# Will this change to a Trainium2 kernel pass its check?

The kernel runs 4 model parts in a row (aimv2, gmlpb, mamba370, rnnt) on the 8 cores of one Trainium2 chip. It is written with Tile and Bass and kept as a source tree under src/, which a build step joins into one file. The check builds it, runs it in the instruction-level simulator with the race detector on, and compares the outputs with a reference. The source before the change passes.

## The change

~~~diff
--- a/src/aimv2/config.py
+++ b/src/aimv2/config.py
@@ -1,12 +1,11 @@
 from src.common.tokens import A, B, C
 T, D, DK = 1280, 1024, 8
 HEADS, E = 8, 128
-HID, HT, TP = 2816, 22, 352
+HID, HT, TP = 2816, 11, 352
 SCALE = 0.088388348
 CHUNKS = [(0, 512), (512, 512), (1024, 256)]
 TILES = T // 128
 PARTS = {"ab": (A + B, range(0, 6)), "c": (C, range(6, 10))}
 TP_TILES = [(0, 128), (128, 128), (256, 96)]
-GROUP = 2
-LOADS = [(0, 4), (4, 4), (8, 4), (12, 4), (16, 4), (20, 2)]
+LOADS = [(0, 4), (4, 4), (8, 3)]
 
--- a/src/aimv2/mlp.py
+++ b/src/aimv2/mlp.py
@@ -1,7 +1,10 @@
-from src.aimv2.config import DK, GROUP, HT, LOADS
+from concourse import bass
+from src.aimv2.config import DK, HT, LOADS
 from src.common.env import ACT, ALU
+from src.common.sends import swap
 from src.common.tables import EXP_TANH, LOG_EXP, use
 N = 96
+COLS = 128 * HT
 def silu_times(env, out, tmp, gate, up):
     nc = env.nc
     nc.scalar.activation(out=tmp, in_=gate, func=ACT.Tanh, scale=0.5)
@@ -11,46 +14,53 @@
     def __init__(self, env):
         self.env, self.w, self.down = env, [], {}
     def load_up(self, first, last):
-        env = self.env
-        src = [env.ins[f"aimv2_w_{n}"].rearrange("(k p) h -> p k h", p=128) for n in ("gate", "up")]
+        env, at = self.env, (self.env.pid % 2) * COLS
+        src = [env.ins[f"aimv2_w_{n}"] for n in ("gate", "up")]
         for i in range(first, last):
             m0, n = LOADS[i]
             w = env.tile(f"w_gu{i}")
             for j in range(2):
-                env.stream.load(w[:, j], src[j][:, :, 128 * m0 : 128 * (m0 + n)])
+                env.stream.load(w[:, j], src[j][:, bass.ds(at + 128 * m0, 128 * n)].rearrange("(k p) h -> p k h", p=128))
             self.w += [(w, m) for m in range(n)]
     def load_down(self, half):
-        w = self.down[half] = self.env.tile(f"w_dn{half}")
-        src = self.env.ins["aimv2_w_down"].rearrange("(h p) d -> p h d", p=128)
-        for h0 in range(0, HT, 11):
-            self.env.stream.load(w[:, h0 : h0 + 11, :], src[:, h0 : h0 + 11, 512 * half : 512 * half + 512])
+        w, at = self.env.tile(f"w_dn{half}"), (self.env.pid % 2) * COLS
+        src = self.env.ins["aimv2_w_down"][bass.ds(at, COLS), 512 * half : 512 * half + 512]
+        self.env.stream.load(w[:], src.rearrange("(h p) d -> p h d", p=128))
+        self.down[half] = w
     def run(self, h2, x2):
-        env, nc, banks = self.env, self.env.nc, self.env.banks([0, 1, 2])
+        env, nc, banks = self.env, self.env.nc, self.env.banks([0, 1])
         self.hid, self.y0T, self.x2 = env.tile("hid_ab"), env.tile("y0T_ab"), x2
         use(env, EXP_TANH)
-        for m0 in range(0, HT, GROUP):
-            ps = banks.tile([128, 2, GROUP, N])
+        for m, (w, i) in enumerate(self.w):
+            ps = banks.tile([128, 2, 2, N])
             for j in range(2):
-                for i in range(GROUP):
-                    w, m = self.w[m0 + i]
-                    for k in range(DK):
-                        nc.tensor.matmul(ps[:, j, i, :], w[:, j, k, 128 * m : 128 * m + 128], h2[:, k, :], start=k == 0, stop=k == DK - 1)
-            env.background("c", 0 if m0 == 0 else 2 if m0 + GROUP == HT else 1)
+                for k in range(DK):
+                    nc.tensor.matmul(ps[:, j], w[:, j, k, 128 * i : 128 * i + 128], h2[:, :, k, :], start=k == 0, stop=k == DK - 1)
+            env.background("c", 0 if m == 0 else 2 if m + 1 == HT else 1)
             env.background("g", 1)
-            silu_times(env, self.hid[:, m0 : m0 + GROUP, :], env.tile("act_ab")[:], ps[:, 0], ps[:, 1])
+            silu_times(env, self.hid[:, m], env.tile("act_ab")[:], ps[:, 0], ps[:, 1])
         use(env, LOG_EXP)
         env.background.finish("g")
-        for _ in self.project(0, 3):
+        for _ in self.project(0, (2, 3)):
             pass
         return self.y0T
-    def project(self, half, bank):
-        nc, acc = self.env.nc, self.env.bank(bank, [128, 4, N])
+    def project(self, half, banks):
+        env, nc = self.env, self.env.nc
+        accs = [env.bank(b, [128, 2, 2, N]) for b in banks]
         for m in range(HT):
             for d in range(4):
-                nc.tensor.matmul(acc[:, d, :], self.down[half][:, m, 128 * d : 128 * d + 128], self.hid[:, m, :], start=m == 0 and d == 0, stop=m == HT - 1 and d == 3)
+                nc.tensor.matmul(accs[d // 2][:, d % 2], self.down[half][:, m, 128 * d : 128 * d + 128], self.hid[:, m], start=m == 0 and d % 2 == 0, stop=m == HT - 1 and d % 2 == 1)
             if m == HT // 2:
                 yield
-        cut = slice(4 * half, 4 * half + 4)
-        nc.vector.tensor_tensor(out=self.y0T[:, cut], in0=acc[:], in1=self.x2[:, cut], op=ALU.add)
+        mine, theirs, got = (env.tile(f"{n}{half}") for n in ("part_own", "part_peer", "part_got"))
+        for j, acc in enumerate(accs):
+            cut = slice(2 * j, 2 * j + 2)
+            (nc.scalar.copy if j else nc.vector.tensor_copy)(out=theirs[:, cut], in_=acc[:, :, 1])
+        swap(env, got[:], theirs[:])
+        for j, acc in enumerate(accs):
+            cut, at = slice(2 * j, 2 * j + 2), 4 * half + 2 * j
+            nc.vector.tensor_tensor(out=mine[:, cut], in0=acc[:, :, 0], in1=self.x2[:, at : at + 2], op=ALU.add)
+        yield
+        self.last = nc.vector.tensor_tensor(out=self.y0T[:, 4 * half : 4 * half + 4], in0=mine[:], in1=got[:], op=ALU.add)
         yield
 
--- a/src/aimv2/oproj.py
+++ b/src/aimv2/oproj.py
@@ -19,8 +19,9 @@
     for d in range(DK):
         nc.tensor.matmul(total[:], env.consts.ones[:], sq[:, d, :], start=d == 0, stop=d == DK - 1)
     rsqrt(env, rs[:], total[:], 1.0 / D)
+    own = h2[:, 0] if part == "ab" else h2[:]
     for j in range(2):
         cut = slice(half * j, half * j + half)
-        nc.vector.tensor_tensor(out=h2[:, cut], in0=xg[:, cut], in1=rs[:].unsqueeze(1).to_broadcast([128, half, n]), op=ALU.mult)
+        nc.vector.tensor_tensor(out=own[:, cut], in0=xg[:, cut], in1=rs[:].unsqueeze(1).to_broadcast([128, half, n]), op=ALU.mult)
     return x2, h2, first
 
--- a/src/aimv2/plan.py
+++ b/src/aimv2/plan.py
@@ -11,17 +11,17 @@
         "x_rs": Buf([128, 2], F32, "start", "a_norm", 4),
         "hT": Buf([128, DK, T], BF16, "a_norm", "a_att"),
         "w_qkv": Buf([128, 3, DK, E], BF16, "start", "a_att"),
-        "qT": Buf([128, T], BF16, "a_qkv", "g_in"),
-        "kT": Buf([128, T], BF16, "a_qkv", "g_in"),
-        "v": Buf([128, TILES, E], BF16, "a_qkv", "g_in"),
-        "att_p": Buf([128, T], BF16, "a_att", "g_in", 2),
-        "att_pt": Buf([128, TILES, 128], BF16, "a_att", "g_in", 2),
-        "att_s": Buf([128, 4], F32, "a_att", "g_in", 4),
-        "att_o": Buf([128, E], BF16, "a_att", "g_in", 2),
+        "qT": Buf([128, T], BF16, "a_qkv", "a_mlp"),
+        "kT": Buf([128, T], BF16, "a_qkv", "a_mlp"),
+        "v": Buf([128, TILES, E], BF16, "a_qkv", "a_mlp"),
+        "att_p": Buf([128, T], BF16, "a_att", "a_mlp", 2),
+        "att_pt": Buf([128, TILES, 128], BF16, "a_att", "a_mlp", 2),
+        "att_s": Buf([128, 4], F32, "a_att", "a_mlp", 4),
+        "att_o": Buf([128, E], BF16, "a_att", "a_mlp", 2),
         "w_o": Buf([128, HEADS, 1024], BF16, "a_norm", "g_spat"),
-        "w_dn0": Buf([128, HT, 512], BF16, "a_qkv", "a_mlp"),
+        "w_dn0": Buf([128, HT, 512], BF16, "a_norm", "a_mlp"),
         "w_dn1": Buf([128, HT, 512], BF16, "m_out", "end"),
-        "hid_ab": Buf([128, HT, 96], BF16, "a_mlp", "end"),
+        "hid_ab": Buf([128, HT, 2, 96], BF16, "a_mlp", "end"),
         "act_ab": Buf([128, 2, 96], F32, "a_mlp", "a_mlp", 3),
         "w_guC": Buf([128, 2, DK, 352], BF16, "g_in", "r_mlp"),
         "w_dnC": Buf([128, 3, 1024], BF16, "g_in", "end"),
@@ -33,7 +33,7 @@
     }
     for i, (_, n) in enumerate(LOADS):
         b[f"w_gu{i}"] = Buf([128, 2, DK, 128 * n], BF16, "a_norm", "a_mlp")
-    for part, att, o, up, end in (("ab", "a_att", "a_oproj", "a_mlp", "end"), ("c", "a_att", "g_in", "m_in", "end")):
+    for part, att, o, up, end in (("ab", "a_att", "a_oproj", "a_mlp", "end"), ("c", "a_att", "a_mlp", "m_in", "end")):
         n = PARTS[part][0]
         b |= {
             f"x_own_{part}": Buf([n, 1024], BF16, "a_norm", "a_att"),
@@ -44,10 +44,14 @@
             f"xg_{part}": Buf([128, DK, n], BF16, o, up),
             f"sq_{part}": Buf([128, DK, n], BF16, o, up),
             f"rs_{part}": Buf([128, n], F32, o, up),
-            f"h2_{part}": Buf([128, DK, n], BF16, o, up),
+            f"h2_{part}": Buf([128, 2, DK, n] if part == "ab" else [128, DK, n], BF16, "start" if part == "ab" else o, up),
             f"y0T_{part}": Buf([128, DK, n], BF16, "a_mlp" if part == "ab" else "r_rec", end),
         }
         for half in range(2):
+            if part == "ab":
+                born, dies = ("a_mlp", "g_in") if half == 0 else ("m_out", "end")
+                b |= {f"part_own{half}": Buf([128, 4, 96], F32, born, dies), f"part_peer{half}": Buf([128, 4, 96], F32, born, dies)}
+                b[f"part_got{half}"] = Buf([128, 4, 96], F32, "start" if half == 0 else born, dies)
             b[f"y0_{part}{half}"] = Buf([n, 512], BF16, "g_in" if part == "ab" else "r_in", "end")
-    return b | vectors.bufs("aimv2", 8, "start", "a_att", "g_in")
+    return b | vectors.bufs("aimv2", 8, "start", "a_att", "a_mlp")
 
--- a/src/aimv2/stages.py
+++ b/src/aimv2/stages.py
@@ -7,12 +7,13 @@
 from src.aimv2.oproj import oproj
 from src.aimv2.qkv import Qkv
 from src.common.exchange import exchange
+from src.common.sends import swap
 from src.common.vectors import Vectors
 class Aimv2:
     def __init__(self, env):
         self.env, ins = env, env.ins
         self.vec = Vectors(env, "aimv2", [("g_m", ins["aimv2_g_m"], 128)])
-        self.qkv, self.mlp = Qkv(env), Mlp(env)
+        self.qkv, self.mlp, self.tp = Qkv(env), Mlp(env), MlpTp(env)
     def attend(self, load_pos):
         env, qkv = self.env, self.qkv
         norm = NormIn(env, qkv)
@@ -24,13 +25,13 @@
         env.load_pid()
         own = {"ab": own_x(env, "ab")}
         self.vec.load()
-        self.mlp.load_up(0, 1)
+        self.mlp.load_up(0, 2)
         self.w_o, self.got, self.mix = env.tile("w_o"), env.tile("got_ab"), {p: env.tile(f"mix_{p}") for p in PARTS}
         env.stream.load(self.w_o[:], env.ins["aimv2_w_o"].rearrange("(k p) d -> p k d", p=128))
         own["c"] = own_x(env, "c")
-        self.mlp.load_up(1, 4)
         load_pos()
-        self.mlp.load_up(4, 5)
+        self.mlp.load_up(2, 3)
+        self.mlp.load_down(0)
         self.xT = {}
         norm.run(lambda: self.xT.update(ab=own_xT(env, "ab", own["ab"], 0)))
         for n in pipelined(env, qkv, [(self.mix["ab"], i) for i in range(6)] + [(self.mix["c"], i) for i in (6, 7)]):
@@ -42,6 +43,7 @@
         env = self.env
         self.x2, self.h2, first = oproj(env, "ab", self.w_o, self.got, self.xT["ab"], self.vec, [0, 1], 2)
         env.stream.hold(first)
+        swap(env, self.h2[:, 1], self.h2[:, 0])
         env.background.add("c", in_background(env, self.qkv, self.mix["c"], (8, 9)))
         env.background.add("c", self.rest_of_c())
     def feed_forward(self):
@@ -54,14 +56,13 @@
         env = self.env
         send(env, "ab", env.y0_rows, 0)
         yield
-        yield from self.mlp.project(1, 7)
+        yield from self.mlp.project(1, (6, 7))
         send(env, "ab", rows(env, "ab", env.y0T, 1, 7), 1)
         yield
     def rest_of_c(self):
         env, got = self.env, self.env.tile("got_c")
         exchange(env, [(got[:], self.mix["c"][:])], True, rearrange="R p S k -> S p R k")
         yield
-        self.tp = MlpTp(env)
         x2, h2, _ = oproj(env, "c", self.w_o, got, self.xT["c"], self.vec, [4, 5], 6)
         yield
         yield from self.tp.run(x2, h2)
--- a/src/common/sends.py
+++ b/src/common/sends.py
@@ -8,6 +8,12 @@
 def route(core):
     peer = get_cc_xor_peer_info(core, core % CORES)
     return peer.peer_pid, peer.peer_routing_id, peer.peer_dma_mask
+def swap(env, dst, src):
+    with env.tc.collective(replica_groups=GROUP, shared_outs=[dst], sems=1, stream=fresh_stream(env)) as cc:
+        for arm in env.tc.SwitchCoreId([POOL], n=ARMS):
+            peer = get_cc_xor_peer_info(arm.logical, 1)
+            cc.remote_dma(dst, src, remote_sem=cc.sems[0], pid=peer.peer_pid, routing_id=peer.peer_routing_id, dma_engine_mask=peer.peer_dma_mask)
+        cc.wait_inc(cc.sems[0], get_cc_xor_peer_info(0, 1).peer_dma_mask.bit_count(), acquire=[dst])
 class Outbox:
     def __init__(self, env, index):
         self.env, self.out = env, env.outs[index]
--- a/src/gmlpb/plan.py
+++ b/src/gmlpb/plan.py
@@ -6,11 +6,11 @@
         "g_wp": Buf([128, TILES, T], BF16, "a_norm", "a_oproj"),
         "long_row": Buf([128, HALF], BF16, "start", "r_in"),
         "short_row": Buf([128, T], BF16, "start", "g_out"),
-        "g_w_in": Buf([128, 2, DK, HALF], BF16, "g_in", "g_in"),
+        "g_w_in": Buf([128, 2, DK, HALF], BF16, "a_oproj", "g_in"),
         "g_w_posT": Buf([N, 8, T], BF16, "g_in", "g_spat"),
         "g_wpT": Buf([128, TILES, T], BF16, "a_oproj", "g_in"),
         "g_gain": Buf([N, 2, HALF], BF16, "a_mlp", "g_in"),
-        "g_w_out": Buf([P, CT, D], BF16, "g_in", "g_out"),
+        "g_w_out": Buf([P, CT, D], BF16, "a_oproj", "g_out"),
         "g_ln_c": Buf([128, DK, N], BF16, "g_in", "g_in"),
         "g_ln_sq": Buf([128, DK, N], BF16, "g_in", "g_in"),
         "g_ln_rs": Buf([128, N], F32, "g_in", "g_in"),
--- a/src/schedule.py
+++ b/src/schedule.py
@@ -28,40 +28,39 @@
             aimv2, gmlpb, mamba, rnnt = Aimv2(env), Gmlpb(env), Mamba(env), Rnnt(env)
             aimv2.attend(gmlpb.prm.load_pos)
             aimv2.cross()
-            aimv2.mlp.load_up(5, 6)
             gmlpb.prm.load()
-            aimv2.mlp.load_down(0)
+            gmlpb.prm.load_in()
+            gmlpb.prm.load_out()
             stores = list(gmlpb.prm.turn_pos(range(4), (4, 5, 6, 7)))
             for keep in stores + list(gmlpb.prm.turn_pos((4, 5), (4, 5))):
                 keep()
+            gmlpb.prm.sort_pos()
             gmlpb.prm.vec.turn(6)
             bg.add("g", gmlpb.prm.gains(3))
             aimv2.feed_forward()
-            gmlpb.prm.load_in()
-            gmlpb.prm.load_out()
-            gmlpb.prm.sort_pos()
+            aimv2.tp.load()
             mamba.prm.load()
             gmlpb.norm()
-            aimv2.tp.load()
             warm(env, 4, 0)
             gmlpb.project(aimv2.first_rows)
             bg.add("m", mamba.prm.prepare())
             bg("m", 5)
-            mamba.prm.load_out(0, 6)
             gmlpb.spatial()
             bg("c", 3)
             gmlpb.finish()
-            mamba.prm.load_out(6, 12)
+            mamba.prm.load_out(0, 8)
             bg.finish("m")
             mamba.enter()
-            for _ in mamba.prm.prepare_out(0, 12):
+            for _ in mamba.prm.prepare_out(0, 8):
                 pass
             bg("c", 6)
             mamba.scan()
             gmlpb.emit()
             bg("rest", 1)
-            mamba.prm.load_out(12, 16)
+            mamba.prm.load_out(8, 16)
             rnnt.prm.load()
+            for _ in mamba.prm.prepare_out(8, 12):
+                pass
             for _ in mamba.prm.prepare_out(12, 16):
                 pass
             bg("c", 3)
~~~

## Review

The diff adds swap in src/common/sends.py, adds pid-based slices to Mlp.load_up, and changes lifetimes in plan.py. Where in src/ are pid, load_pid, fresh_stream, collective and stream.hold used?

~~~text
$ grep -rnE '\bpid\b|load_pid|fresh_stream|collective\(|stream\.hold|class |GROUP|wait_inc|critical|\.banks?\(' src
src/aimv2/stages.py:11:class Aimv2:
src/aimv2/stages.py:24:        env.load_pid()
src/aimv2/stages.py:44:        env.stream.hold(first)
src/aimv2/config.py:10:GROUP = 2
src/aimv2/norm_in.py:10:class NormIn:
src/aimv2/norm_in.py:12:        self.env, self.qkv, self.banks = env, qkv, env.banks([0, 1])
src/aimv2/norm_in.py:67:    xo, x, pid = env.tile(f"x_own_{part}"), env.ins["aimv2_x"], env.pid
src/aimv2/norm_in.py:69:        env.stream.load(xo[at : at + n, :], x[bass.ds(pid * n + base, n), :])
src/aimv2/norm_in.py:73:    ps = env.bank(bank, [128, DK, rows], BF16)
src/aimv2/mlp.py:1:from src.aimv2.config import DK, GROUP, HT, LOADS
src/aimv2/mlp.py:10:class Mlp:
src/aimv2/mlp.py:28:        env, nc, banks = self.env, self.env.nc, self.env.banks([0, 1, 2])
src/aimv2/mlp.py:31:        for m0 in range(0, HT, GROUP):
src/aimv2/mlp.py:32:            ps = banks.tile([128, 2, GROUP, N])
src/aimv2/mlp.py:34:                for i in range(GROUP):
src/aimv2/mlp.py:38:            env.background("c", 0 if m0 == 0 else 2 if m0 + GROUP == HT else 1)
src/aimv2/mlp.py:40:            silu_times(env, self.hid[:, m0 : m0 + GROUP, :], env.tile("act_ab")[:], ps[:, 0], ps[:, 1])
src/aimv2/mlp.py:47:        nc, acc = self.env.nc, self.env.bank(bank, [128, 4, N])
src/aimv2/mlp_tp.py:7:class MlpTp:
src/aimv2/mlp_tp.py:14:            env.stream.load(self.w[:, j], ins[f"aimv2_w_{key}"][:, bass.ds(env.pid * TP, TP)].rearrange("(k p) h -> p k h", p=128))
src/aimv2/mlp_tp.py:16:            env.stream.load(self.w_dn[:n, m, :], ins["aimv2_w_down"][bass.ds(env.pid * TP + h0, n), :])
src/aimv2/mlp_tp.py:25:            ps = [env.bank(b, [128, CORES, C]) for b in (4, 5)]
src/aimv2/mlp_tp.py:33:        banks, part = env.banks([4, 5]), env.tile("part_c")
src/aimv2/mlp_tp.py:43:        ps = env.bank(4, [128, DK, C])
src/aimv2/attention.py:10:class Block:
src/aimv2/attention.py:16:        self.s, st = env.bank(self.s_bank, [128, 1536]), env.tile("att_s")
src/aimv2/attention.py:26:        nc, self.ps = self.env.nc, [self.env.bank(b, [128, 8, 128], BF16) for b in self.t_banks]
src/aimv2/qkv.py:3:class Qkv:
src/aimv2/qkv.py:8:        self.banks = env.banks([2, 3, 4, 5])
src/aimv2/qkv.py:29:        nc, ps = self.env.nc, self.env.bank(bank, [128, 4, E])
src/aimv2/qkv.py:48:        self.banks = self.env.banks([7, 6])
src/aimv2/emit.py:6:    ps, y = env.bank(bank, [n, 4, 128], BF16), env.tile(f"y0_{part}{half}")
src/aimv2/oproj.py:7:    total, half, first = env.bank(rms_bank, [128, n]), DK // 2, None
src/aimv2/oproj.py:9:        ps, cut = env.bank(banks[j], [128, half, n]), slice(half * j, half * j + half)
src/common/sends.py:4:from src.common.exchange import GROUP, fresh_stream
src/common/sends.py:11:class Outbox:
src/common/sends.py:18:        with env.tc.collective(replica_groups=GROUP, shared_outs=[box[:, :]], sems=1, stream=fresh_stream(env)) as cc:
src/common/sends.py:26:                    cc.wait_inc(sem, total, acquire=[box[:, :]])
src/common/sends.py:28:                    pid, rid, mask = route(arm.logical)
src/common/sends.py:30:                        cc.remote_dma(view(box, rank), rows, remote_sem=sem, pid=pid, routing_id=rid, dma_engine_mask=mask)
(102 lines in all)
~~~

The grep showed pid used in norm_in.py and mlp_tp.py as a slice base, load_pid called at stages.py:24, and Outbox using collective with fresh_stream from exchange.py. It did not show where the memory of a Buf is placed. What does the folder src/common contain in its Python files about tiles and streams?

~~~text
$ grep -rnE '^class |^    def |^def |PHASES|SBUF|phase' src/common
src/common/tokens.py:5:def seq_views(send):
src/common/tokens.py:7:def by_owner(nat, view):
src/common/tokens.py:11:def seq_parts(rows):
src/common/sends.py:8:def route(core):
src/common/sends.py:11:class Outbox:
src/common/sends.py:12:    def __init__(self, env, index):
src/common/sends.py:16:    def send(self, parts):
src/common/sends.py:31:    def store(self, views):
src/common/warm.py:1:def warm(env, n, bank=7):
src/common/arena.py:7:class Buf:
src/common/arena.py:14:    def bytes(self):
src/common/arena.py:17:def first_fit(bufs, stages, key):
src/common/arena.py:29:def place(bufs, stages):
src/common/arena.py:34:    assert top <= LIMIT, f"SBUF plan needs {top} of {LIMIT} bytes"
src/common/arena.py:36:class Arena:
src/common/arena.py:37:    def __init__(self, env, stages, bufs):
src/common/arena.py:40:    def tile(self, name, shape=None):
src/common/arena.py:45:    def bank(self, i, shape, dtype=F32):
src/common/arena.py:48:class Banks:
src/common/arena.py:49:    def __init__(self, arena, banks):
src/common/arena.py:51:    def tile(self, shape, dtype=F32):
src/common/stream.py:3:class Stream:
src/common/stream.py:4:    def __init__(self, env):
src/common/stream.py:6:    def load(self, dst, src):
src/common/stream.py:11:    def hold(self, after):
src/common/tables.py:3:def use(env, name):
src/common/rows.py:1:def add_row(env, out, tile, cut, j=0, **flags):
src/common/rows.py:3:def broadcast(env, out, tile, cut, j, bank):
src/common/consts.py:14:class Consts:
src/common/consts.py:15:    def __init__(self, env):
src/common/vectors.py:2:def bufs(name, n, born, turned, dies):
src/common/vectors.py:4:def clear_rows(env, names):
src/common/vectors.py:8:class Vectors:
src/common/vectors.py:9:    def __init__(self, env, name, parts):
src/common/vectors.py:16:    def load(self):
src/common/vectors.py:20:    def turn(self, bank):
src/common/vectors.py:24:    def col(self, key, i=0, rows=128):
src/common/env.py:5:class Env:
src/common/env.py:6:    def __init__(self, tc, ins, outs, stages, bufs):
src/common/env.py:9:    def __enter__(self):
(56 lines in all)
~~~

The grep placed Buf, first_fit, place and Arena in src/common/arena.py from line 7 on. How does first_fit decide which tiles may share bytes?

~~~text
$ cat -n src/common/arena.py | sed -n '1,60p'
1	from dataclasses import dataclass
2	from math import prod
3	from concourse import mybir
4	BF16, F32 = mybir.dt.bfloat16, mybir.dt.float32
5	LIMIT, BANK = 207 * 1024, 2048
6	@dataclass
7	class Buf:
8	    shape: list
9	    dtype: object
10	    born: str
11	    dies: str
12	    slots: int = 1
13	    @property
14	    def bytes(self):
15	        size = prod(self.shape[1:]) * (2 if self.dtype == BF16 else 4)
16	        return (size + 31) // 32 * 32 * self.slots
17	def first_fit(bufs, stages, key):
18	    at, done = {}, []
19	    for name, b in sorted(bufs.items(), key=key):
20	        lo, hi = stages.index(b.born), stages.index(b.dies)
21	        assert lo <= hi, name
22	        off = 0
23	        for o, size, l, h in sorted(done):
24	            if l <= hi and lo <= h and o < off + b.bytes and off < o + size:
25	                off = o + size
26	        at[name] = off
27	        done.append((off, b.bytes, lo, hi))
28	    return max(o + s for o, s, _, _ in done), at
29	def place(bufs, stages):
30	    span = lambda b: stages.index(b.dies) - stages.index(b.born) + 1
31	    keys = [lambda kv: (-kv[1].bytes, kv[0]), lambda kv: (-kv[1].bytes * span(kv[1]), kv[0]), lambda kv: (-span(kv[1]), -kv[1].bytes, kv[0])]
32	    keys += [lambda kv: (kv[1].bytes < 4096, -span(kv[1]), -kv[1].bytes, kv[0]), lambda kv: (kv[1].bytes < 8192, stages.index(kv[1].born), -kv[1].bytes, kv[0])]
33	    top, at = min((first_fit(bufs, stages, k) for k in keys), key=lambda r: r[0])
34	    assert top <= LIMIT, f"SBUF plan needs {top} of {LIMIT} bytes"
35	    return at
36	class Arena:
37	    def __init__(self, env, stages, bufs):
38	        self.bufs, self.at, self.count = bufs, place(bufs, stages), {}
39	        self.sbuf, self.psum = env.pool("arena"), env.psum_pool("banks")
40	    def tile(self, name, shape=None):
41	        b, n = self.bufs[name], self.count.get(name, 0)
42	        self.count[name] = n + 1
43	        off = self.at[name] + b.bytes // b.slots * (n % b.slots)
44	        return self.sbuf.tile(list(shape or b.shape), b.dtype, offset=off, name=f"{name}_{n}")
45	    def bank(self, i, shape, dtype=F32):
46	        n = self.count[i] = self.count.get(i, 0) + 1
47	        return self.psum.tile(list(shape), dtype, offset=BANK * i, name=f"bank{i}_{n}")
48	class Banks:
49	    def __init__(self, arena, banks):
50	        self.arena, self.banks, self.n = arena, list(banks), 0
51	    def tile(self, shape, dtype=F32):
52	        self.n += 1
53	        return self.arena.bank(self.banks[(self.n - 1) % len(self.banks)], shape, dtype)
~~~

Arena places names by stage lifetimes with five sort keys, so each changed lifetime can move each offset; two names whose stages do not meet may share bytes. Following the plan.py hunk: which lifetimes do the other tiles of aimv2 have?

~~~text
$ cat -n src/aimv2/plan.py | sed -n '1,56p'
1	from src.aimv2.config import DK, E, HEADS, HT, LOADS, PARTS, T, TILES
2	from src.common import vectors
3	from src.common.arena import BF16, F32, Buf
4	def bufs():
5	    b = {
6	        "x": Buf([128, 1024], BF16, "start", "a_norm", 10),
7	        "xn": Buf([128, 1024], BF16, "a_norm", "a_norm", 4),
8	        "x_sq": Buf([128, 1024], BF16, "a_norm", "a_norm", 2),
9	        "g_a16": Buf([128, DK], BF16, "start", "a_norm"),
10	        "g_a": Buf([128, DK], F32, "start", "a_norm"),
11	        "x_rs": Buf([128, 2], F32, "start", "a_norm", 4),
12	        "hT": Buf([128, DK, T], BF16, "a_norm", "a_att"),
13	        "w_qkv": Buf([128, 3, DK, E], BF16, "start", "a_att"),
14	        "qT": Buf([128, T], BF16, "a_qkv", "g_in"),
15	        "kT": Buf([128, T], BF16, "a_qkv", "g_in"),
16	        "v": Buf([128, TILES, E], BF16, "a_qkv", "g_in"),
17	        "att_p": Buf([128, T], BF16, "a_att", "g_in", 2),
18	        "att_pt": Buf([128, TILES, 128], BF16, "a_att", "g_in", 2),
19	        "att_s": Buf([128, 4], F32, "a_att", "g_in", 4),
20	        "att_o": Buf([128, E], BF16, "a_att", "g_in", 2),
21	        "w_o": Buf([128, HEADS, 1024], BF16, "a_norm", "g_spat"),
22	        "w_dn0": Buf([128, HT, 512], BF16, "a_qkv", "a_mlp"),
23	        "w_dn1": Buf([128, HT, 512], BF16, "m_out", "end"),
24	        "hid_ab": Buf([128, HT, 96], BF16, "a_mlp", "end"),
25	        "act_ab": Buf([128, 2, 96], F32, "a_mlp", "a_mlp", 3),
26	        "w_guC": Buf([128, 2, DK, 352], BF16, "g_in", "r_mlp"),
27	        "w_dnC": Buf([128, 3, 1024], BF16, "g_in", "end"),
28	        "h2_c_all": Buf([128, DK, 512], BF16, "g_in", "r_mlp"),
29	        "act_c": Buf([128, 512], F32, "g_out", "end", 2),
30	        "hid_c": Buf([128, 3, 512], BF16, "g_out", "end"),
31	        "part_c": Buf([128, 8, DK, 64], BF16, "m_out", "end"),
32	        "sums_c": Buf([128, 8, DK, 64], BF16, "r_rec", "end"),
33	    }
34	    for i, (_, n) in enumerate(LOADS):
35	        b[f"w_gu{i}"] = Buf([128, 2, DK, 128 * n], BF16, "a_norm", "a_mlp")
36	    for part, att, o, up, end in (("ab", "a_att", "a_oproj", "a_mlp", "end"), ("c", "a_att", "g_in", "m_in", "end")):
37	        n = PARTS[part][0]
38	        b |= {
39	            f"x_own_{part}": Buf([n, 1024], BF16, "a_norm", "a_att"),
40	            f"xT_{part}": Buf([128, DK, n], BF16, "a_norm" if part == "ab" else "a_att", up),
41	            f"mix_{part}": Buf([128, HEADS, n], BF16, att, up),
42	            f"got_{part}": Buf([128, HEADS, n], BF16, "start" if part == "ab" else o, up),
43	            f"x2_{part}": Buf([128, DK, n], F32, o, end),
44	            f"xg_{part}": Buf([128, DK, n], BF16, o, up),
45	            f"sq_{part}": Buf([128, DK, n], BF16, o, up),
46	            f"rs_{part}": Buf([128, n], F32, o, up),
47	            f"h2_{part}": Buf([128, DK, n], BF16, o, up),
48	            f"y0T_{part}": Buf([128, DK, n], BF16, "a_mlp" if part == "ab" else "r_rec", end),
49	        }
50	        for half in range(2):
51	            b[f"y0_{part}{half}"] = Buf([n, 512], BF16, "g_in" if part == "ab" else "r_in", "end")
52	    return b | vectors.bufs("aimv2", 8, "start", "a_att", "g_in")
~~~

The diff changes stages.py and plan.py together. Following the stages.py hunk: at which points are the tiles created?

~~~text
$ cat -n src/aimv2/stages.py | sed -n '1,80p'
1	from src.aimv2.attention import in_background, pipelined
2	from src.aimv2.config import PARTS
3	from src.aimv2.emit import rows, send
4	from src.aimv2.mlp import Mlp
5	from src.aimv2.mlp_tp import MlpTp
6	from src.aimv2.norm_in import NormIn, own_x, own_xT
7	from src.aimv2.oproj import oproj
8	from src.aimv2.qkv import Qkv
9	from src.common.exchange import exchange
10	from src.common.vectors import Vectors
11	class Aimv2:
12	    def __init__(self, env):
13	        self.env, ins = env, env.ins
14	        self.vec = Vectors(env, "aimv2", [("g_m", ins["aimv2_g_m"], 128)])
15	        self.qkv, self.mlp = Qkv(env), Mlp(env)
16	    def attend(self, load_pos):
17	        env, qkv = self.env, self.qkv
18	        norm = NormIn(env, qkv)
19	        norm.load([0, 1])
20	        qkv.load_gain()
21	        for key, tiles in (("k", (2, 3)), ("q", (4, 5)), ("v", (6, 7, 8, 9))):
22	            qkv.load(key)
23	            norm.load(tiles)
24	        env.load_pid()
25	        own = {"ab": own_x(env, "ab")}
26	        self.vec.load()
27	        self.mlp.load_up(0, 1)
28	        self.w_o, self.got, self.mix = env.tile("w_o"), env.tile("got_ab"), {p: env.tile(f"mix_{p}") for p in PARTS}
29	        env.stream.load(self.w_o[:], env.ins["aimv2_w_o"].rearrange("(k p) d -> p k d", p=128))
30	        own["c"] = own_x(env, "c")
31	        self.mlp.load_up(1, 4)
32	        load_pos()
33	        self.mlp.load_up(4, 5)
34	        self.xT = {}
35	        norm.run(lambda: self.xT.update(ab=own_xT(env, "ab", own["ab"], 0)))
36	        for n in pipelined(env, qkv, [(self.mix["ab"], i) for i in range(6)] + [(self.mix["c"], i) for i in (6, 7)]):
37	            if n == 6:
38	                exchange(env, [(self.got[:], self.mix["ab"][:])], rearrange="R p S k -> S p R k")
39	        self.xT["c"] = own_xT(env, "c", own["c"], 3)
40	        self.vec.turn(4)
41	    def cross(self):
42	        env = self.env
43	        self.x2, self.h2, first = oproj(env, "ab", self.w_o, self.got, self.xT["ab"], self.vec, [0, 1], 2)
44	        env.stream.hold(first)
45	        env.background.add("c", in_background(env, self.qkv, self.mix["c"], (8, 9)))
46	        env.background.add("c", self.rest_of_c())
47	    def feed_forward(self):
48	        env = self.env
49	        env.y0T = self.mlp.run(self.h2, self.x2)
50	    def first_rows(self):
51	        self.env.y0_rows = rows(self.env, "ab", self.env.y0T, 0, 3)
52	        self.env.background.add("rest", self.rest())
53	    def rest(self):
54	        env = self.env
55	        send(env, "ab", env.y0_rows, 0)
56	        yield
57	        yield from self.mlp.project(1, 7)
58	        send(env, "ab", rows(env, "ab", env.y0T, 1, 7), 1)
59	        yield
60	    def rest_of_c(self):
61	        env, got = self.env, self.env.tile("got_c")
62	        exchange(env, [(got[:], self.mix["c"][:])], True, rearrange="R p S k -> S p R k")
63	        yield
64	        self.tp = MlpTp(env)
65	        x2, h2, _ = oproj(env, "c", self.w_o, got, self.xT["c"], self.vec, [4, 5], 6)
66	        yield
67	        yield from self.tp.run(x2, h2)
68	        for half in range(2):
69	            send(env, "c", rows(env, "c", self.tp.y0T, half, 5), half)
70	            yield
~~~

plan.py ends qT, kT, v and the att tiles at g_in before the change and at a_mlp after it, and rest_of_c allocates got_c after the background attention. How many background steps does in_background yield, set against the 11 steps that Mlp.run takes from queue c?

~~~text
$ cat -n src/aimv2/attention.py | sed -n '1,80p'
1	from src.aimv2.config import CHUNKS, E, T, TILES
2	from src.common.arena import BF16, F32
3	from src.common.env import ACT, ALU, AX
4	from src.common.tokens import A, B0, C0
5	HALF = TILES // 2
6	def owner_view(mix, tile):
7	    t0 = 128 * tile
8	    n, col, t0 = (64, 0, t0) if t0 < B0 else (32, A, t0 - B0) if t0 < C0 else (64, 0, t0 - C0)
9	    return mix[:, t0 // n : (t0 + 128) // n, col : col + n]
10	class Block:
11	    def __init__(self, env, qkv, mix, i, s_bank, t_banks):
12	        self.env, self.qkv, self.i, self.out = env, qkv, i, owner_view(mix, i)
13	        self.s_bank, self.t_banks = s_bank, t_banks
14	    def scores(self):
15	        env, nc, qkv = self.env, self.env.nc, self.qkv
16	        self.s, st = env.bank(self.s_bank, [128, 1536]), env.tile("att_s")
17	        self.bias, self.total, self.inv = (st[:, j : j + 1] for j in range(3))
18	        for t0, n in CHUNKS:
19	            nc.tensor.matmul(self.s[:, t0 : t0 + n], qkv.qT[:, 128 * self.i : 128 * self.i + 128], qkv.kT[:, t0 : t0 + n], start=True, stop=True)
20	    def top_of_row(self):
21	        self.env.nc.vector.tensor_reduce(out=self.bias, in_=self.s[:, :T], axis=AX.X, op=ALU.max, negate=True)
22	    def exp(self):
23	        self.p, self.pt = self.env.tile("att_p"), self.env.tile("att_pt")
24	        self.env.nc.scalar.activation(out=self.p[:], in_=self.s[:, :T], func=ACT.Exp, bias=self.bias, accum_out=self.total)
25	    def turn(self):
26	        nc, self.ps = self.env.nc, [self.env.bank(b, [128, 8, 128], BF16) for b in self.t_banks]
27	        for h, ps in enumerate(self.ps):
28	            for j in range(HALF):
29	                nc.tensor.transpose(out=ps[:, j, :], in_=self.p[:, 128 * (HALF * h + j) : 128 * (HALF * h + j + 1)], identity=self.env.consts.ident[:])
30	            nc.vector.tensor_copy(out=self.pt[:, HALF * h : HALF * h + HALF, :], in_=ps[:, :HALF, :])
31	    def values(self):
32	        nc = self.env.nc
33	        self.acc = self.ps[1][:, HALF : HALF + 2, :].rearrange("p a b -> p (a b)").bitcast(F32)
34	        for j in range(TILES):
35	            nc.tensor.matmul(self.acc, self.pt[:, j, :], self.qkv.v[:, j, :], start=j == 0, stop=j == TILES - 1)
36	    def inverse(self):
37	        self.env.nc.vector.reciprocal(out=self.inv, in_=self.total)
38	    def divide(self):
39	        self.o = self.env.tile("att_o")
40	        self.env.nc.scalar.activation(out=self.o[:], in_=self.acc, func=ACT.Copy, scale=self.inv)
41	    def turn_back(self, bank):
42	        self.back = bank[:, HALF + 2, :]
43	        self.env.nc.tensor.transpose(out=self.back, in_=self.o[:], identity=self.env.consts.ident[:])
44	    def emit(self):
45	        self.env.nc.scalar.copy(out=self.out, in_=self.back.rearrange("p (c n) -> p c n", c=self.out.shape[1]))
46	def pipelined(env, qkv, jobs):
47	    blocks = [Block(env, qkv, mix, i, 3 * (n % 2), (6, 7)) for n, (mix, i) in enumerate(jobs)]
48	    for b in blocks[:2]:
49	        b.scores()
50	        b.top_of_row()
51	    blocks[0].exp()
52	    qkv.values_left()
53	    blocks[1].exp()
54	    qkv.queries_left()
55	    for n, b in enumerate(blocks):
56	        if n and n + 1 < len(blocks):
57	            blocks[n + 1].exp()
58	        b.turn()
59	        b.inverse()
60	        if n:
61	            blocks[n - 1].turn_back(b.ps[0])
62	        if n + 2 < len(blocks):
63	            blocks[n + 2].scores()
64	            blocks[n + 2].top_of_row()
65	        b.values()
66	        if n:
67	            blocks[n - 1].emit()
68	        b.divide()
69	        yield n
70	    b.turn_back(b.ps[1])
71	    b.emit()
72	    yield n + 1
73	def in_background(env, qkv, mix, tiles):
74	    for i in tiles:
75	        b = Block(env, qkv, mix, i, 4, (7, 7))
76	        b.scores()
77	        b.top_of_row()
78	        yield
79	        b.exp()
80	        yield
~~~

stages.py calls norm.load, norm.run and own_xT, and the hunk of stages.py loads w_dn0 before norm.run. When are the tiles of x and hT used in norm_in.py?

~~~text
$ cat -n src/aimv2/norm_in.py | sed -n '1,80p'
1	from concourse import bass
2	from src.aimv2.config import D, DK, PARTS, TILES
3	from src.common.arena import BF16
4	from src.common.env import ACT, ALU
5	from src.common.norms import rsqrt
6	from src.common.tables import LOG_EXP, use
7	from src.common.tokens import A, B, B0, C, C0
8	from src.common.warm import warm
9	DVE_SQUARES = (3, 7)
10	class NormIn:
11	    def __init__(self, env, qkv):
12	        self.env, self.qkv, self.banks = env, qkv, env.banks([0, 1])
13	        self.x = [env.tile("x") for _ in range(TILES)]
14	    def load(self, tiles):
15	        for i in tiles:
16	            self.env.stream.load(self.x[i][:], self.env.ins["aimv2_x"][128 * i : 128 * i + 128, :])
17	    def squares(self, pair):
18	        env, self.rs = self.env, self.env.tile("x_rs")
19	        for j in range(2):
20	            i, sq = 2 * pair + j, env.tile("x_sq")
21	            x, total = self.x[i][:], self.rs[:, j : j + 1]
22	            if i in DVE_SQUARES:
23	                env.nc.vector.scalar_tensor_tensor(out=sq[:], in0=x, scalar=1.0, in1=x, op0=ALU.mult, op1=ALU.mult, accum_out=total)
24	            else:
25	                env.nc.scalar.activation(out=sq[:], in_=x, func=ACT.Square, accum_out=total)
26	        rsqrt(env, self.rs[:], self.rs[:], 1.0 / D)
27	    def scale(self, pair):
28	        self.xn = [self.env.tile("xn") for _ in range(2)]
29	        for j in range(2):
30	            self.env.nc.vector.tensor_scalar(out=self.xn[j][:], in0=self.x[2 * pair + j][:], scalar1=self.rs[:, j : j + 1], scalar2=None, op0=ALU.mult)
31	    def turn(self):
32	        self.ps = []
33	        for xn in self.xn:
34	            ps, dims = self.banks.tile([128, DK, 128], BF16), xn[:].rearrange("t (p k) -> t k p", k=DK)
35	            for k in range(DK):
36	                self.env.nc.tensor.transpose(out=ps[:, k, :], in_=dims[:, k, :], identity=self.env.consts.ident[:])
37	            self.ps.append(ps)
38	    def store(self, pair):
39	        for j, ps in enumerate(self.ps):
40	            at = 128 * (2 * pair + j)
41	            self.env.nc.vector.tensor_copy(out=self.qkv.hT[:, :, at : at + 128], in_=ps[:])
42	    def run(self, before_last):
43	        env, qkv, pairs = self.env, self.qkv, TILES // 2
44	        use(env, LOG_EXP)
45	        warm(env, 11)
46	        for n in range(pairs):
47	            self.squares(n)
48	            if n:
49	                self.store(n - 1)
50	            self.scale(n)
51	            self.turn()
52	            if n == 0:
53	                qkv.fold(1, env.nc.vector)
54	                qkv.fold(2, env.nc.gpsimd)
55	            if n == 2:
56	                qkv.fold(0, env.nc.vector)
57	            if n < 3:
58	                warm(env, (6, 11, 4)[n])
59	            if n == 4:
60	                qkv.store()
61	            qkv.after_pair(n - 1)
62	        self.store(pairs - 1)
63	        qkv.after_pair(pairs - 1)
64	        qkv.store()
65	        before_last()
66	def own_x(env, part):
67	    xo, x, pid = env.tile(f"x_own_{part}"), env.ins["aimv2_x"], env.pid
68	    for at, n, base in {"ab": ((0, A, 0), (A, B, B0)), "c": ((0, C, C0),)}[part]:
69	        env.stream.load(xo[at : at + n, :], x[bass.ds(pid * n + base, n), :])
70	    return xo
71	def own_xT(env, part, xo, bank):
72	    nc, rows, xT = env.nc, PARTS[part][0], env.tile(f"xT_{part}")
73	    ps = env.bank(bank, [128, DK, rows], BF16)
74	    for k in range(DK):
75	        nc.tensor.transpose(out=ps[:, k, :], in_=xo[:, 128 * k : 128 * k + 128], identity=env.consts.ident[:rows, :rows])
76	    nc.scalar.copy(out=xT[:], in_=ps[:])
77	    return xT
~~~

NormIn receives the Qkv object in stages.py, and the grep showed the banks 2, 3, 4, 5 and 7, 6 in qkv.py. Where does Qkv read g_a and allocate w_qkv, qT, kT and v?

~~~text
$ cat -n src/aimv2/qkv.py | sed -n '1,70p'
1	from src.aimv2.config import DK, E, SCALE
2	from src.common.env import ACT, ALU
3	class Qkv:
4	    def __init__(self, env):
5	        self.env, self.waiting = env, []
6	        self.hT, self.w = env.tile("hT"), env.tile("w_qkv")
7	        self.qT, self.kT, self.v = (env.tile(n) for n in ("qT", "kT", "v"))
8	        self.banks = env.banks([2, 3, 4, 5])
9	    def load(self, key):
10	        self.env.stream.load(self.w[:, "qkv".index(key)], self.env.ins[f"aimv2_w_{key}"].rearrange("(p k) e -> p k e", k=DK))
11	    def load_gain(self):
12	        self.gain16, self.gain = self.env.tile("g_a16"), self.env.tile("g_a")
13	        self.env.stream.load(self.gain16[:], self.env.ins["aimv2_g_a"].rearrange("(p k) -> p k", k=DK))
14	    def fold(self, j, eng):
15	        if j == 1:
16	            eng.tensor_copy(out=self.gain[:], in_=self.gain16[:])
17	        for k in range(DK):
18	            eng.tensor_scalar(out=self.w[:, j, k, :], in0=self.w[:, j, k, :], scalar1=self.gain[:, k : k + 1], scalar2=None, op0=ALU.mult)
19	    def project(self, j, t0, n):
20	        nc, ps, dst = self.env.nc, self.banks.tile([128, 512]), (self.qT, self.kT)[j]
21	        for k in range(DK):
22	            nc.tensor.matmul(ps[:, :n], self.w[:, j, k, :], self.hT[:, k, t0 : t0 + n], start=k == 0, stop=k == DK - 1)
23	        self.waiting.append((dst[:, t0 : t0 + n], ps[:, :n], 1.0 if j else SCALE))
24	    def store(self):
25	        for out, ps, scale in self.waiting:
26	            self.env.nc.scalar.activation(out=out, in_=ps, func=ACT.Copy, scale=scale)
27	        self.waiting = []
28	    def value(self, tiles, bank):
29	        nc, ps = self.env.nc, self.env.bank(bank, [128, 4, E])
30	        for c, i in enumerate(tiles):
31	            for k in range(DK):
32	                nc.tensor.matmul(ps[:, c, :], self.hT[:, k, 128 * i : 128 * i + 128], self.w[:, 2, k, :], start=k == 0, stop=k == DK - 1)
33	        nc.vector.tensor_copy(out=self.v[:, tiles[0] : tiles[-1] + 1, :], in_=ps[:, : len(tiles)])
34	    def after_pair(self, pair):
35	        if pair == 1:
36	            self.project(1, 0, 512)
37	        if pair == 2:
38	            self.project(0, 0, 512)
39	        if pair == 3:
40	            self.project(1, 512, 512)
41	            self.value(range(4), 6)
42	        if pair == 4:
43	            self.project(1, 1024, 256)
44	    def values_left(self):
45	        self.value(range(4, 8), 7)
46	        self.value(range(8, 10), 6)
47	    def queries_left(self):
48	        self.banks = self.env.banks([7, 6])
49	        self.project(0, 512, 512)
50	        self.project(0, 1024, 256)
51	        self.store()
~~~

attention.py lines 73-80 show two yields per tile before the print ends, so the full count is open. qkv.py line 7 creates qT, kT and v at construction, although plan.py says born a_qkv, and load_gain line 12 creates g_a later. Open hazards: g_a or x placed on qT, kT or v; part_got1 written by the peer without readiness; pair order. Which tiles and stages share the early memory?

~~~text
$ grep -rnE 'Buf\([^)]*"(start|a_norm)", |Buf\(.*, born|STAGES|"a_norm", "a_qkv"|^(HALF|N|P|CT|TILES|DK|D|T|PARTS|A|B|C|B0|HID|A, B, C)\b.*=' src
src/aimv2/config.py:2:T, D, DK = 1280, 1024, 8
src/aimv2/config.py:4:HID, HT, TP = 2816, 22, 352
src/aimv2/config.py:7:TILES = T // 128
src/aimv2/config.py:8:PARTS = {"ab": (A + B, range(0, 6)), "c": (C, range(6, 10))}
src/aimv2/mlp.py:4:N = 96
src/aimv2/plan.py:6:        "x": Buf([128, 1024], BF16, "start", "a_norm", 10),
src/aimv2/plan.py:7:        "xn": Buf([128, 1024], BF16, "a_norm", "a_norm", 4),
src/aimv2/plan.py:8:        "x_sq": Buf([128, 1024], BF16, "a_norm", "a_norm", 2),
src/aimv2/plan.py:9:        "g_a16": Buf([128, DK], BF16, "start", "a_norm"),
src/aimv2/plan.py:10:        "g_a": Buf([128, DK], F32, "start", "a_norm"),
src/aimv2/plan.py:11:        "x_rs": Buf([128, 2], F32, "start", "a_norm", 4),
src/aimv2/plan.py:12:        "hT": Buf([128, DK, T], BF16, "a_norm", "a_att"),
src/aimv2/plan.py:13:        "w_qkv": Buf([128, 3, DK, E], BF16, "start", "a_att"),
src/aimv2/plan.py:21:        "w_o": Buf([128, HEADS, 1024], BF16, "a_norm", "g_spat"),
src/aimv2/plan.py:35:        b[f"w_gu{i}"] = Buf([128, 2, DK, 128 * n], BF16, "a_norm", "a_mlp")
src/aimv2/plan.py:39:            f"x_own_{part}": Buf([n, 1024], BF16, "a_norm", "a_att"),
src/aimv2/attention.py:5:HALF = TILES // 2
src/schedule.py:18:STAGES = "start a_norm a_qkv a_att a_oproj a_mlp g_in g_spat g_out m_in m_mix m_out r_in r_rec r_mlp end".split()
src/schedule.py:21:    with Env(tc, ins, outs, STAGES, bufs) as env:
src/common/tokens.py:2:A, B, C = 64, 32, 64
src/common/tokens.py:3:B0, C0 = CORES * A, CORES * (A + B)
src/common/consts.py:5:    "one32": Buf([128, 512], F32, "start", "start"),
src/common/consts.py:6:    "ident": Buf([128, 128], BF16, "start", LAST),
src/common/consts.py:7:    "ones": Buf([128, 128], BF16, "start", LAST),
src/common/consts.py:8:    "pick": Buf([128, 4, 128], BF16, "start", LAST),
src/common/consts.py:9:    "mean": Buf([128, 128], BF16, "start", LAST),
src/common/consts.py:10:    "tri": Buf([128, 512], BF16, "start", LAST),
src/common/consts.py:11:    "causal": Buf([128, 128], F32, "start", LAST),
src/common/consts.py:12:    "eps": Buf([128, 1], F32, "start", LAST),
src/common/vectors.py:3:    return {f"{name}_rows": Buf([128, 128], BF16, "start", turned), f"{name}_cols": Buf([128, n], F32, born, dies)}
src/gmlpb/config.py:1:T, D, DK = 768, 512, 4
src/gmlpb/config.py:2:HALF, MY, P = 1536, 192, 96
src/gmlpb/config.py:3:CT = HALF // P
src/gmlpb/config.py:4:TILES = T // 128
src/gmlpb/config.py:5:N = 96
src/gmlpb/plan.py:6:        "g_wp": Buf([128, TILES, T], BF16, "a_norm", "a_oproj"),
src/gmlpb/plan.py:7:        "long_row": Buf([128, HALF], BF16, "start", "r_in"),
src/gmlpb/plan.py:8:        "short_row": Buf([128, T], BF16, "start", "g_out"),
src/mamba370/config.py:1:T, D, DK = 512, 512, 4
src/mamba370/config.py:6:TILES = T // 128
(44 lines in all)
~~~

The diff reuses fresh_stream and GROUP in the new swap, and sends.py imports them from src/common/exchange.py. What does the third argument of exchange do?

~~~text
$ cat -n src/common/exchange.py | sed -n '1,60p'
1	from src.common.tokens import CORES
2	GROUP = [list(range(CORES))]
3	def fresh_stream(env):
4	    env.streams = getattr(env, "streams", 0) + 1
5	    return f"own{env.streams}"
6	def exchange(env, moves, background=False, **pattern):
7	    dsts = [d for d, _ in moves]
8	    with env.tc.collective(replica_groups=GROUP, shared_outs=dsts, sems=1, stream=fresh_stream(env) if background else None) as cc:
9	        inc = sum(cc.remote_dma_broadcast_einops(d, s, remote_sem=cc.sems[0], **pattern) for d, s in moves)
10	        cc.wait_inc(cc.sems[0], inc, acquire=dsts)
~~~

exchange.py line 8 shows that the third argument selects a fresh stream; readiness handling lies in collective, so part_got1 is open. The stages.py hunk moves MlpTp(env) from rest_of_c to Aimv2.__init__, ahead of x and g_a. Which tiles does the MlpTp constructor create, and which are created only in load or run?

~~~text
$ cat -n src/aimv2/mlp_tp.py | sed -n '1,58p'
1	from concourse import bass
2	from src.aimv2.config import DK, TP, TP_TILES
3	from src.aimv2.mlp import silu_times
4	from src.common.env import ALU
5	from src.common.exchange import exchange
6	from src.common.tokens import C, CORES
7	class MlpTp:
8	    def __init__(self, env):
9	        self.env = env
10	    def load(self):
11	        env, ins = self.env, self.env.ins
12	        self.w, self.w_dn = env.tile("w_guC"), env.tile("w_dnC")
13	        for j, key in enumerate(("gate", "up")):
14	            env.stream.load(self.w[:, j], ins[f"aimv2_w_{key}"][:, bass.ds(env.pid * TP, TP)].rearrange("(k p) h -> p k h", p=128))
15	        for m, (h0, n) in enumerate(TP_TILES):
16	            env.stream.load(self.w_dn[:n, m, :], ins["aimv2_w_down"][bass.ds(env.pid * TP + h0, n), :])
17	    def run(self, x2, h2):
18	        env, nc = self.env, self.env.nc
19	        h_all = env.tile("h2_c_all")
20	        flat = h_all[:].rearrange("p a b -> p (a b)").rearrange("p (r k n) -> p r k n", r=CORES, k=DK)
21	        exchange(env, [(flat, h2[:])], True, repeat="R p k n -> S p R k n")
22	        yield
23	        hid = env.tile("hid_c")
24	        for m, (h0, n) in enumerate(TP_TILES):
25	            ps = [env.bank(b, [128, CORES, C]) for b in (4, 5)]
26	            for j in range(2):
27	                for k in range(DK):
28	                    nc.tensor.matmul(ps[j][:n], self.w[:, j, k, h0 : h0 + n], flat[:, :, k, :], start=k == 0, stop=k == DK - 1)
29	                    if k % 4 == 3:
30	                        yield
31	            silu_times(env, hid[:n, m, :], env.tile("act_c")[:n], *(p[:n].rearrange("p r c -> p (r c)") for p in ps))
32	            yield
33	        banks, part = env.banks([4, 5]), env.tile("part_c")
34	        for d in range(DK):
35	            ps = banks.tile([128, CORES, C])
36	            for m, (_, n) in enumerate(TP_TILES):
37	                nc.tensor.matmul(ps[:], self.w_dn[:n, m, 128 * d : 128 * d + 128], hid[:n, m, :], start=m == 0, stop=m == 2)
38	            nc.scalar.copy(out=part[:, :, d, :], in_=ps[:])
39	            yield
40	        sums, self.y0T = env.tile("sums_c"), env.tile("y0T_c")
41	        exchange(env, [(sums[:], part[:])], True, rearrange="R p S d n -> S p R d n")
42	        yield
43	        ps = env.bank(4, [128, DK, C])
44	        for r in range(CORES):
45	            nc.tensor.matmul(ps[:], env.consts.ident[:], sums[:, r], start=r == 0, stop=r == CORES - 1)
46	        nc.vector.tensor_tensor(out=self.y0T[:], in0=ps[:], in1=x2[:], op=ALU.add)
47	        yield
~~~

mlp_tp.py shows that the constructor creates no tile, which closes its move. Open is the early claim: qT, kT and v (born a_qkv) precede x and g_a, and mix (born a_att) is claimed before norm.run folds with g_a. How does Tile treat a claim at an offset whose earlier tile still has uses to come, and does collective wait for readiness of shared_outs?

~~~text
$ grep -rnE '[Oo]verlap.*(tile|slot|offset)|(tile|slot).*overlap|[Rr]eleas.*(tile|slot|after)|used after|shared_outs|deadlock|implicit.*releas' docs
(library or docs, not printed)
~~~

The docs search pointed to 02-tile.md lines 48 and 87: where tiles placed with offset= share bytes, the first write of a tile, not its claim, waits for the last use of the tiles written there before; and a signal that permits writes by other cores must name the tile, in its release= or in shared_outs of the collective. That closes the early claim of qT, kT and v. Bank 6, the end of aimv2_cols and the swap count stay open. Does the changed kernel pass the check?

## Verdict

1. The change gives each core of a pair half of the hidden columns, swaps h2 and partial sums, and moves loads and lifetimes.
2. Memory: arena.py 17-28 separates tiles whose stages meet. w_dn0 is now loaded before norm.run, where fold(1) first writes g_a (qkv.py 15-16). Its birth moves from a_qkv to a_norm, and g_a lives until a_norm, so their bytes are apart. h2_ab and part_got0 are born at start.
3. qT, kT and v are claimed early, but are written from n == 4 of norm.run or later, after the last reads of x and after the folds at n == 0 and n == 2. The order of first writes decides.
4. Swap: fresh_stream (exchange.py 3-5) gives each swap its own stream name, and dst is in shared_outs. This likely orders the writes of the peer, also for part_got1. The increment of remote_dma against the mask bit count was not read, so it is open.
5. Mlp.run takes 0 + 9 + 2 = 11 steps from queue c before and after. The yields past attention.py line 80 were not read, so the new end a_mlp of qT, kT, v and aimv2_cols is open; oproj for c may run later.
6. project(1) now also holds bank 6 over a yield; its other users there are open.
7. The weightiest risk that was followed, w_dn0 against g_a, comes out safe. With the open points weighed, a pass is likely.

Forecast: passes.

## The check

~~~text
tile_stack_aimv2_gmlpb_mamba370_rnnt.py: 52 modules, 1645 lines
Relative error of output 0 in the simulator: 3.546e-03
Relative error of output 1 in the simulator: 5.655e-03
Relative error of output 2 in the simulator: 7.378e-03
Relative error of output 3 in the simulator: 8.672e-03
1 passed
~~~

## What the pass rests on

The check answered that the changed kernel passes, with four relative errors below 0.009. The point followed furthest was w_dn0, loaded before norm.run yet kept apart from g_a by its birth at a_norm. Does the kernel still pass if only that birth goes back to a_qkv, so that arena.py may place w_dn0 on tiles whose life ends at a_norm?

The birth a_norm of w_dn0 in src/aimv2/plan.py keeps its bytes apart from tiles that die at a_norm. The load of w_dn0 now precedes norm.run, so its first write precedes the first write of g_a in Qkv.fold(1). With birth a_qkv, first_fit may place w_dn0 on g_a. The write of g_a would then wait for the last reader of w_dn0 in Mlp.project(0), which itself needs the keys folded with g_a. That is a cycle of waits, likely reported by the scheduler at the build as a deadlock.

~~~diff
--- a/src/aimv2/plan.py
+++ b/src/aimv2/plan.py
@@ -19,7 +19,7 @@
         "att_s": Buf([128, 4], F32, "a_att", "a_mlp", 4),
         "att_o": Buf([128, E], BF16, "a_att", "a_mlp", 2),
         "w_o": Buf([128, HEADS, 1024], BF16, "a_norm", "g_spat"),
-        "w_dn0": Buf([128, HT, 512], BF16, "a_norm", "a_mlp"),
+        "w_dn0": Buf([128, HT, 512], BF16, "a_qkv", "a_mlp"),
         "w_dn1": Buf([128, HT, 512], BF16, "m_out", "end"),
         "hid_ab": Buf([128, HT, 2, 96], BF16, "a_mlp", "end"),
         "act_ab": Buf([128, 2, 96], F32, "a_mlp", "a_mlp", 3),
~~~

Deadlock, likely at the build in Tile's scheduler: g_a waits for the release of w_dn0, whose readers depend on g_a. If w_dn0 lands on x_sq instead, another deadlock is likely.

~~~text
tile_stack_aimv2_gmlpb_mamba370_rnnt.py: 52 modules, 1645 lines
E   concourse.bass_interp.DeadlockException: Deadlock detected!
E   Tile w_dn0_0_192 (needed by I-193, InstDMACopy from src/common/stream.py:7) is waiting for a slot of tag 'offset=110592 bytes=11264 bufs=1 align_bytes=32' of pool 'arena' (bufs=1); live tiles on the bytes of that tag's free slots: g_a16_0_153.
E   If tiles on the same bytes must be live at the same time, give one of them other bytes, for example with offset= or a larger ring window.
Core 0 deadlocked waiting for tile slot w_dn0_0_192 (space=SB, bytes=1441792, tag=Some("offset=110592 bytes=11264 bufs=1 align_bytes=32_arena_95")) in I-193
(cores stuck: [0]; every core's waits and its program are in check.log)
1 failed
~~~

## Why

In the changed kernel, Aimv2.attend loads w_dn0 before norm.run, while g_a16, loaded earlier, is still to be read in Qkv.fold(1). The birth a_norm of w_dn0 in src/aimv2/plan.py makes first_fit keep the two apart, since g_a16 lives until a_norm. With only that birth back at a_qkv, Tile's scheduler reported a deadlock at the build: w_dn0 waited for a slot on whose bytes g_a16 was live. The forecast named the failure rightly but had g_a waiting for w_dn0; the message shows w_dn0 waiting, with g_a16 live. The runs do not isolate the swap count, bank 6 or the end of aimv2_cols. In these runs w_dn0, loaded before norm.run, held with birth a_norm and failed with a_qkv, while the earlier source, loading it after cross, held with a_qkv.

Read before the verdict: src/common/arena.py:1-60, src/aimv2/plan.py:1-56, src/aimv2/stages.py:1-80, src/aimv2/attention.py:1-80, src/aimv2/norm_in.py:1-80, src/aimv2/qkv.py:1-70, src/common/exchange.py:1-60, src/aimv2/mlp_tp.py:1-58.
